# Will this change to a Trainium2 kernel pass its check?

The kernel runs 3 model parts in a row (pe, gru, lumina) on the 8 cores of one Trainium2 chip. It is written with Tile and Bass and kept as a source tree under src/, which a build step joins into one file. The check builds it, runs it in the instruction-level simulator with the race detector on, and compares the outputs with a reference. The source before the change passes.

## The change

~~~diff
--- a/src/common/banks.py
+++ b/src/common/banks.py
@@ -22,7 +22,8 @@
     ("gate_h", (4,), "gru", "gru", ()),
     ("state", (5, 6), "down", "gru", ()),
     ("warm_gru", (7,), "gru", "gru", ()),
-    ("late", (1, 3), "gru", "gru_out", ("gate_rx", "gate_z")),
+    ("shift", (7, 3), "gru", "gru", ("gate_z", "warm_gru")),
+    ("late", (1, 3), "gru", "gru_out", ("gate_rx", "gate_z", "shift")),
     ("norm_x", (0, 2), "gru_out", "l_in", ()),
     ("rows1_late", (5,), "gru_out", "l_in", ()),
     ("angles", (7,), "l_in", "l_in", ()),
--- a/src/common/consts.py
+++ b/src/common/consts.py
@@ -6,6 +6,7 @@
     ("k_minus", 1024, (P, P), BF, "start", "end"),
     ("k_neghalf", 3200, (P, 1), F32, "start", "end"),
     ("k_eps", 3232, (P, 2), F32, "start", "end"),
+    ("k_32th", 3968, (P, 1), BF, "start", "end"),
 )
 EPS_COLS = (1e-5, 1e-6)
 def tables():
@@ -23,6 +24,7 @@
     batch.load(nc.scalar, sb.k_mats[:, :, :].rearrange("p a b -> p (a b)"), packed[:, :])
     batch.load(nc.scalar, sb.k_minus[:, :], minus[:, :])
     nc.gpsimd.memset(sb.k_neghalf[:, :], -0.5)
+    nc.gpsimd.memset(sb.k_32th[:, :], 1 / 32)
     for i, eps in enumerate(EPS_COLS):
         inst = nc.gpsimd.memset(sb.k_eps[:, i : i + 1], eps)
     k.pool.chain(inst)
--- a/src/gru/layer.py
+++ b/src/gru/layer.py
@@ -19,9 +19,13 @@
         if c == 0:
             state.first(self.k, self.g, self.small, self.blank)
         self.last = mark
-def run(k, entry, start):
+def run(k, entry, start, fold):
     g, late = entry.g, output.Output(k, 2, 1, banks.of("late"))
-    steps.run(k, g, entry.last, {0: start, steps.STEPS - 1: late.seed})
+    def seed():
+        k.pe.after(k.act, fold.rows)
+        late.seed()
+    fills = {s: fold.scale for s in range(1, 5)} | {5: fold.keep_shift}
+    steps.run(k, g, entry.last, {0: start, 4: fold.shift, 5: seed}, fills)
     tables.use(k, tables.ATTENTION)
     return g, late
 def early_rows(k, g):
--- a/src/gru/plan.py
+++ b/src/gru/plan.py
@@ -21,6 +21,6 @@
     ("g_n", A0 + 27392, (P, 192), F32, "gru", "gru"),
     ("g_t", A0 + 28160, (P, 192), F32, "gru", "gru"),
     ("g_y1", W_DN + 16384, (P, 2, 768), BF, "gru", "l_wo"),
-    ("g_yT", W_DN + 19456, (P, 6, 64), BF, "gru", "l_wo"),
+    ("g_yT", A0 + 17664, (P, 6, 64), BF, "gru", "l_wo"),
 )
 
--- a/src/gru/steps.py
+++ b/src/gru/steps.py
@@ -41,7 +41,7 @@
     for call in pieces[KC + 1 :]:
         call()
     return [*marks, of_state(k, g, s, "z", z, False)]
-def gates(k, g, s, marks):
+def gates(k, g, s, marks, fill):
     nc, sb = k.nc, k.sb
     rx, z, h = sb.bank(BANKS_RX[s // 2 % 2]), sb.bank(BANKS_Z[s // 2 % 2]), sb.bank(BANK_H)
     k.act.after(k.pe, marks[0])
@@ -50,6 +50,7 @@
     k.dve.after(k.pe, marks[1])
     k.dve.chain(nc.vector.tensor_mul(sb.g_t[:, :], sb.g_r[:, :], h[:, 0:EACH]))
     g.added[s] = k.dve.mark(nc.vector.tensor_add(sb.g_t[:, :], sb.g_t[:, :], rx[:, EACH : 2 * EACH]))
+    fill()
     k.act.after(k.pe, marks[2])
     k.act.after(k.dve, g.read.get(s - 1))
     sig_z = k.act.mark(nc.scalar.activation(out=sb.g_z[:, :], in_=z[:, 0:EACH], func=ACT.Sigmoid))
@@ -60,21 +61,21 @@
     zh = k.dve.mark(state.old(k, sb.g_zhb[:, :]))
     k.dve.after(k.act, tanh)
     return zh, k.dve.mark(state.minus_new(k, sb.g_nub[:, :]))
-def run(k, g, y_last, calls):
+def run(k, g, y_last, calls, fills):
     sb = k.sb
     for i in range(2):
         k.stream.wait(k.pe, f"g_w_in{i}")
     k.pe.after(k.dve, y_last)
     pieces = []
     for s in range(STEPS):
-        zh, new = gates(k, g, s, products(k, g, s))
+        zh, new = gates(k, g, s, products(k, g, s), fills.get(s, lambda: None))
         if s % 2 == 0 and s + 2 < STEPS:
             pieces = pair_pieces(k, s // 2 + 1)
         ahead, behind = FILL[s % 2]
         for call in pieces[:ahead]:
             call()
-        if not pieces:
-            warm(k, BANK_SPARE, 3 if s + 1 < STEPS else 2)
+        if s + 1 == STEPS:
+            warm(k, BANK_SPARE, 2)
         if s in calls:
             calls[s]()
         state.turn(k, g, s + 1, zh, new, lambda: state.old(k, sb.g_zh[:, :]))
--- a/src/lumina/config.py
+++ b/src/lumina/config.py
@@ -8,6 +8,5 @@
 EPS = 1e-6
 SCALE = 0.125
 GRU_WIDTH = 768
-ORDER = tuple(range(12))
 SHIFT_A, GAIN_A, GATE_A, SHIFT_M, GAIN_M, GATE_M = range(6)
 
--- a/src/lumina/enter.py
+++ b/src/lumina/enter.py
@@ -1,8 +1,8 @@
 from src.common import banks, consts, norm, rope
 from src.common.lines import Batch
 from src.common.names import ACT, ALU, P
-from src.lumina import load, mod
-from src.lumina.config import EPS, GRU_WIDTH, ORDER, OWN, SHIFT_A, XC
+from src.lumina import load
+from src.lumina.config import EPS, GRU_WIDTH, OWN, XC
 BANK_ANGLES, BANKS_NORM = banks.of("angles"), banks.of("norm_x")
 def norm_and_send(k, g, late):
     nc, sb = k.nc, k.sb
@@ -39,17 +39,8 @@
     return angles.copied
 def blank(k):
     nc, sb = k.nc, k.sb
-    nc.vector.memset(sb.l_qa[64:128, :, :], 0.0)
-    nc.vector.memset(sb.l_ka[64:128, :, :], 1.0)
-    return k.dve.mark(nc.vector.memset(sb.l_va[:, :, :, :], 1.0))
-def spread(k, gains):
-    sb, marks = k.sb, []
-    k.act.after(k.dve, gains)
-    k.dve.after(k.dve, gains)
-    for i, c in enumerate(ORDER):
-        dst = sb.l_hT[:, c].rearrange("p (r t) -> p r t", t=32)
-        line = (k.dve, k.act, k.dve)[i % 3]
-        k.x.arrived(line, "nall")
-        marks.append((line, norm.affine(k, line, dst, sb.l_nall[:, :, c % XC], sb.l_g1[:, c : c + 1], mod.vector(k, SHIFT_A, c))))
-    return marks
+    k.pool.after(k.pe, k.down_done)
+    nc.gpsimd.memset(sb.l_qa[64:128, :, :], 0.0)
+    k.pool.chain(nc.gpsimd.memset(sb.l_ka[64:128, :, :], 1.0))
+    return k.pool.mark(nc.gpsimd.memset(sb.l_va[:, :, :, :], 1.0))
 
--- /dev/null
+++ b/src/lumina/fold.py
@@ -0,0 +1,51 @@
+from src.common import banks
+from src.common.names import ACT, ALU, P
+from src.lumina.config import KC, SHIFT_A, XC
+BANKS_SHIFT = banks.of("shift")
+PARTS = ((0, 384), (384, 192))
+class Fold:
+    def __init__(self, k):
+        self.k, self.scaled, self.folded, self.rows = k, [], [], 0
+        sb = k.sb
+        self.first = (sb.l_f0, sb.l_f1, sb.l_f2, sb.l_f3, sb.l_f4, sb.l_f5)
+    def ready(self, line):
+        for i in range(5):
+            self.k.stream.wait(line, f"l_qkv{i}")
+        line.after(self.k.dve, self.k.gains)
+    def scale(self):
+        k, c = self.k, len(self.scaled)
+        self.ready(k.act)
+        inst = k.nc.scalar.activation(out=self.first[c][:, :], in_=k.sb.l_w_qkv[:, c], func=ACT.Copy, scale=k.sb.l_g1[:, c : c + 1])
+        self.scaled.append(k.act.mark(inst))
+    def shift(self):
+        k, sb = self.k, self.k.sb
+        self.ready(k.pe)
+        for c in range(KC):
+            j = c % 4
+            lhs = sb.l_sh[:, c : c + 1].broadcast_to([P, 32])
+            for bank, (at, n) in zip(BANKS_SHIFT, PARTS):
+                out = sb.bank(bank)[32 * j : 32 * j + 32, 0:n]
+                inst = k.nc.tensor.matmul(out, lhsT=lhs, rhs=sb.l_w_qkv[:, c, at : at + n], start=c < 4, stop=c >= KC - 4, skip_group_check=True)
+        self.shifted = k.pe.mark(inst)
+    def keep_shift(self):
+        k = self.k
+        k.act.after(k.pe, self.shifted)
+        for bank, (at, n) in zip(BANKS_SHIFT, PARTS):
+            self.rows = k.act.mark(k.nc.scalar.copy(k.sb.l_brow[:, at : at + n], k.sb.bank(bank)[:, 0:n]))
+    def weights(self):
+        k, sb = self.k, self.k.sb
+        k.dve.after(k.pe, self.shifted)
+        for c in range(XC):
+            k.dve.after(k.act, self.scaled[c])
+            w = sb.l_w_qkv
+            inst = k.nc.vector.scalar_tensor_tensor(
+                out=w[:, c], in0=w[:, c + XC], scalar=sb.l_g1[:, c + XC : c + XC + 1], in1=self.first[c][:, :], op0=ALU.mult, op1=ALU.add
+            )
+            self.folded.append(k.dve.mark(inst))
+    def seed(self, out, at, n, turned):
+        k, sb = self.k, self.k.sb
+        k.pe.after(k.act, self.rows)
+        rows, by = sb.l_brow[:, at : at + n], sb.k_32th[:, :].broadcast_to([P, out.shape[1] if turned else P])
+        lhs, rhs = (rows, by) if turned else (by, rows)
+        k.nc.tensor.matmul(out, lhsT=lhs, rhs=rhs, start=True, stop=False, skip_group_check=True)
+
--- a/src/lumina/layer.py
+++ b/src/lumina/layer.py
@@ -1,4 +1,4 @@
-from src.lumina import attention, enter, load, mod, output, project
+from src.lumina import attention, enter, load, output, project
 def prefetch_early(k):
     for key, out, in_ in load.projection_weights(k):
         k.stream.push(key, out, in_, [(k.pe, k.up_done[7])])
@@ -10,8 +10,8 @@
         self.batch, self.mark = enter.load_angles(k), None
     def make(self, k):
         self.mark = enter.tables(k, self.batch)
-def project_heads(k, angles, ones):
-    return project.run(k, enter.spread(k, mod.gains(k)), angles, ones)
+def project_heads(k, fold, angles, ones):
+    return project.run(k, fold, angles, ones)
 def weigh_heads(k, turns, v):
     output.partials(k, attention.run(k, turns, v))
 def middle(k, x):
--- a/src/lumina/mod.py
+++ b/src/lumina/mod.py
@@ -1,6 +1,6 @@
 from src.common import banks, vectors
 from src.common.names import ACT, P
-from src.lumina.config import GAIN_A, GAIN_M, KC
+from src.lumina.config import GAIN_A, GAIN_M, KC, SHIFT_A
 BANK = banks.of("mod")
 def vector(k, which, c=0, count=1):
     at = KC * which + c
@@ -39,6 +39,7 @@
 def gains(k):
     nc, sb = k.nc, k.sb
     k.x.arrived(k.dve, "mod")
+    nc.vector.tensor_copy(sb.l_sh[:, :], vector(k, SHIFT_A, 0, KC))
     nc.vector.tensor_scalar_add(sb.l_g1[:, :], vector(k, GAIN_A, 0, KC), 1.0)
     return k.dve.mark(nc.vector.tensor_scalar_add(sb.l_g2[:, :], vector(k, GAIN_M, 0, KC), 1.0))
 
--- a/src/lumina/plan.py
+++ b/src/lumina/plan.py
@@ -1,5 +1,5 @@
 from src.common.names import BF, F32, P
-from src.pe.plan import A0
+from src.pe.plan import A0, W_DN
 W0 = 68608
 V0 = 4096
 L0, L1 = A0, A0 + 29184 + 18048
@@ -24,7 +24,15 @@
     ("l_cx", L0 + 1920, (P, 6, 32), F32, "l_in", "l_in"),
     ("l_sqx", L0 + 2688, (P, 6, 32), BF, "l_in", "l_in"),
     ("l_rx", L0 + 3072, (P, 2, 32), F32, "l_in", "l_in"),
-    ("l_nall", L0 + 7680, (P, 8, 6, 32), BF, "up", "l_in"),
+    ("l_nall", L0 + 7680, (P, 8, 6, 32), BF, "up", "l_qkv"),
+    ("l_sh", 3936, (P, 12), BF, "start", "end"),
+    ("l_brow", W0 + 22272, (P, 576), BF, "gru", "l_qkv"),
+    ("l_f0", L0 + 5120, (P, 576), F32, "gru", "l_in"),
+    ("l_f1", L0 + 10752, (P, 576), F32, "gru", "l_in"),
+    ("l_f2", L0 + 13056, (P, 576), F32, "gru", "l_in"),
+    ("l_f3", L0 + 15360, (P, 576), F32, "gru", "l_in"),
+    ("l_f4", L0 + 52480, (P, 576), F32, "gru", "l_in"),
+    ("l_f5", W0 + 19968, (P, 576), F32, "gru", "l_in"),
     ("l_xT", L1, (P, 6, 32), BF, "l_in", "l_wo"),
     ("l_angx", W0 + 84480, (P, 8, 2, 32, 2), BF, "gru", "l_in"),
     ("l_angn", W0 + 86528, (P, 2, 2, 32), BF, "gru", "l_in"),
@@ -32,16 +40,15 @@
     ("l_sinT", W0 + 87296, (P, 256), BF, "gru", "l_qkv"),
     ("l_recv", V0, (P, 8, 384), BF, "l_in", "l_down"),
     ("l_h2all", V0 + 6144, (P, 8, 12, 32), BF, "l_in", "l_ff"),
-    ("l_hT", V0 + 12288, (P, 12, 256), BF, "l_in", "l_qkv"),
     ("l_sq", V0 + 18432, (P, 3, 256), BF, "l_qkv", "l_qkv"),
     ("l_rs", V0 + 19968, (P, 3, 256), F32, "l_qkv", "l_qkv"),
     ("l_ln", V0 + 23040, (P, 3, 256), F32, "l_qkv", "l_qkv"),
     ("l_qg", V0 + 26112, (P, 3, 256), BF, "l_qkv", "l_qkv"),
     ("l_t1", V0 + 27648, (P, 3, 256), BF, "l_qkv", "l_qkv"),
     ("l_t2", V0 + 29184, (P, 3, 256), BF, "l_qkv", "l_qkv"),
-    ("l_qa", V0 + 30720, (P, 3, 256), BF, "l_in", "l_att"),
-    ("l_ka", V0 + 32256, (P, 3, 256), BF, "l_in", "l_att"),
-    ("l_va", V0 + 33792, (P, 2, 3, 128), BF, "l_in", "l_att"),
+    ("l_qa", W_DN + 19456, (P, 3, 256), BF, "gru", "l_att"),
+    ("l_ka", W_DN + 20992, (P, 3, 256), BF, "gru", "l_att"),
+    ("l_va", W_DN + 22528, (P, 2, 3, 128), BF, "gru", "l_att"),
     ("l_PT", V0 + 35328, (P, 3, 2, 256), BF, "l_att", "l_att"),
     ("l_lnr", V0 + 38400, (P, 2, 256), F32, "l_att", "l_att"),
     ("l_rl", V0 + 40448, (P, 2, 256), F32, "l_att", "l_att"),
--- a/src/lumina/project.py
+++ b/src/lumina/project.py
@@ -1,8 +1,7 @@
 from src.common import banks, consts, norm, rope, vectors
 from src.common.names import ACT, ALU, P
-from src.lumina.config import EPS, KC, ORDER, TOKENS
+from src.lumina.config import EPS, TOKENS, XC
 BANKS, BANKS_MEAN, BANKS_V = banks.of("pack"), banks.of("mean"), banks.of("l_v")
-LOADS = (("l_qkv0",), ("l_qkv1",), ("l_qkv2", "l_qkv3"))
 def packs(sb):
     low, high = slice(0, 64), slice(64, 128)
     return (
@@ -10,14 +9,17 @@
         ("lumina_gk", [(low, sb.l_ka[0:64, 0]), (high, sb.l_ka[0:64, 1])]),
         ("lumina_gqk", [(low, sb.l_qa[0:64, 2]), (high, sb.l_ka[0:64, 2])]),
     )
-def product(k, i, h):
+def seed(k, fold):
+    for i in range(3):
+        fold.seed(k.sb.bank(BANKS[i])[:, 0:TOKENS], i * P, P, True)
+    for t in range(2):
+        fold.seed(k.sb.bank(BANKS_V[t])[:, 0:192], 384, 192, False)
+def product(k, i, fold):
     nc, sb = k.nc, k.sb
     ps = sb.bank(BANKS[i])[:, 0:TOKENS]
-    for key in LOADS[i]:
-        k.stream.wait(k.pe, key)
-    for j, c in enumerate(ORDER):
-        k.pe.after(*h[j])
-        inst = nc.tensor.matmul(ps, lhsT=sb.l_w_qkv[:, c, i * P : (i + 1) * P], rhs=sb.l_hT[:, c], start=(j == 0), stop=(j == KC - 1))
+    for c in range(XC):
+        k.pe.after(k.dve, fold.folded[c])
+        inst = nc.tensor.matmul(ps, lhsT=sb.l_w_qkv[:, c, i * P : (i + 1) * P], rhs=sb.l_nall[:, :, c], start=False, stop=(c == XC - 1), skip_group_check=True)
     raw = k.pe.mark(inst)
     k.act.after(k.pe, raw)
     return raw, k.act.mark(nc.scalar.activation(out=sb.l_sq[:, i], in_=ps, func=ACT.Square))
@@ -30,33 +32,36 @@
     k.dve.after(k.pe, raw)
     k.dve.after(k.act, m)
     return k.dve.mark(nc.vector.scalar_tensor_tensor(out=sb.l_qg[:, i], in0=sb.bank(BANKS[i])[:, 0:TOKENS], scalar=vectors.col(k, gain), in1=sb.l_rs[:, i], op0=ALU.mult, op1=ALU.mult))
-def values(k, t, h):
+def values(k, t):
     nc, sb = k.nc, k.sb
     ps = sb.bank(BANKS_V[t])[:, 0:192]
-    k.stream.wait(k.pe, "l_qkv4")
-    for c in range(KC):
-        inst = nc.tensor.matmul(ps, lhsT=sb.l_hT[:, c, t * P : (t + 1) * P], rhs=sb.l_w_qkv[:, c, 384:576], start=(c == 0), stop=(c == KC - 1))
+    for c in range(XC):
+        for i in range(4):
+            rows = ps[32 * i : 32 * i + 32]
+            inst = nc.tensor.matmul(rows, lhsT=sb.l_nall[:, 4 * t + i, c], rhs=sb.l_w_qkv[:, c, 384:576], start=False, stop=(c == XC - 1), skip_group_check=True)
     k.act.after(k.pe, k.pe.mark(inst))
     for head in range(3):
         at = 64 * (head % 2)
         inst = nc.scalar.copy(sb.l_va[:, t, head, at : at + 64], ps[:, 64 * head : 64 * head + 64])
     return k.act.mark(inst)
-def run(k, h, tables, ones):
+def run(k, fold, tables, ones):
     sb = k.sb
     raws, squares, turns = {}, {}, {}
     plan = packs(sb)
     k.pe.after(k.act, tables)
-    raws[0], squares[0] = product(k, 0, h)
-    raws[1], squares[1] = product(k, 1, h)
+    seed(k, fold)
+    k.x.arrived(k.pe, "nall")
+    raws[0], squares[0] = product(k, 0, fold)
+    raws[1], squares[1] = product(k, 1, fold)
     normed = {0: head_norm(k, 0, raws[0], squares[0], plan[0][0])}
-    raws[2], squares[2] = product(k, 2, h)
+    raws[2], squares[2] = product(k, 2, fold)
     normed[1] = head_norm(k, 1, raws[1], squares[1], plan[1][0])
-    k.act.after(k.dve, ones)
-    values(k, 0, h)
+    k.act.after(k.pool, ones)
+    values(k, 0)
     normed[2] = head_norm(k, 2, raws[2], squares[2], plan[2][0])
     for i in range(3):
         if i == 1:
-            v = values(k, 1, h)
+            v = values(k, 1)
         k.dve.after(k.act, tables)
         turns[i] = rope.rotate(k, sb.l_qg[:, i], (k.dve, normed[i]), TOKENS, sb.l_cosT[:, :], sb.l_sinT[:, :], BANKS[i], (k.dve, normed[i]), sb.l_t1[:, i], sb.l_t2[:, i], plan[i][1])
     return turns, v
--- a/src/main.py
+++ b/src/main.py
@@ -17,6 +17,7 @@
         self.pool, self.sp = Line(tc, nc.gpsimd, "pool"), Line(tc, nc.sync, "sp")
         self.stream, self.x = Stream(tc, self.sp), Exchange(tc, nc)
         self.up_done, self.wo_done, self.down_done, self.cols, self.mod, self.norms, self.send_free = {}, 0, 0, 0, 0, None, 0
+        self.gains = 0
         self.sb = Arena(tc.nc, [*consts.ROWS, *vectors.ROWS, *pe_plan.ROWS, *gru_plan.ROWS, *lumina_plan.ROWS])
         consts.name_matrices(self.sb)
 def input_shard_spec():
--- a/src/pe/layer.py
+++ b/src/pe/layer.py
@@ -60,6 +60,7 @@
         k.x.departed(line, k.x.sent)
     gru_layer.prefetch(k)
     lumina_layer.prefetch_early(k)
+    k.gains = mod.gains(k)
     entry = gru_layer.Entry(k, gru_layer.small_loads(k, [(k.pe, k.wo_done)]))
     return mlp.down(k, act, x2_mark, entry.chunk), entry
 
--- a/src/schedule.py
+++ b/src/schedule.py
@@ -5,7 +5,7 @@
 from src.common.warm import warm
 from src.gru import layer as gru
 from src.gru.output import rows as rows_of
-from src.lumina import enter, plan
+from src.lumina import enter, fold, plan
 from src.lumina import layer as lumina
 from src.lumina import mlp as mlp_of_lumina
 from src.pe import layer as pe
@@ -18,10 +18,12 @@
     y0, y1, y2 = Rows(k, "y0", 160, 1024), Rows(k, "y1", 96, 768), Rows(k, "y2", 32, 1536)
     with passage(k, "trunk", plan.trunk_use(sb.rows), (), (y0, y1)):
         y, entry = pe.run(k)
-        angles = lumina.Angles(k)
-        g, late = gru.run(k, entry, lambda: lumina.prefetch_late(k))
+        angles, ones, folded = lumina.Angles(k), enter.blank(k), fold.Fold(k)
+        g, late = gru.run(k, entry, lambda: lumina.prefetch_late(k), folded)
         x = enter.norm_and_send(k, g, late)
-        ones = enter.blank(k)
+        folded.scale()
+        folded.scale()
+        folded.weights()
         last = rows_of(k, sb.l_xT[:, :, :], (k.dve, x), banks.of("rows1_late"), sb.g_y1[:, 1], k.act)
         wide, narrow = mlp.rows(k, y)
         k.pe.after(k.dve, narrow)
@@ -29,7 +31,7 @@
         k.x.arrived(k.pool, "nall")
         y0.send(k, 0, 128, sb.pe_y0n[:, 0], (k.act, wide))
         y0.send(k, 128, 32, sb.pe_y0n[0:32, 1], (k.dve, narrow))
-        turns, v = lumina.project_heads(k, angles.mark, ones)
+        turns, v = lumina.project_heads(k, folded, angles.mark, ones)
         y1.send(k, 64, 32, sb.g_y1[0:32, 1], (k.act, last))
         y1.send(k, 0, 64, sb.g_y1[0:64, 0], gru.early_rows(k, g))
     with passage(k, "heads", plan.HEADS_USE):
~~~

## Review

The diff to src/lumina/plan.py gives offsets relative to A0, W_DN and W0 = 68608, with stage names as lifetimes; l_qa now starts at W_DN + 19456. What value does A0 have, where is W_DN, and which pe tiles live near those offsets and until which stage?

~~~text
$ cat -n src/pe/plan.py | sed -n '1,45p'
1	from src.common.names import BF, F32, P
2	W_QKV, W_O, W_UP, W_DN, A0 = 4096, 10240, 26624, 92160, 157696
3	X_TILES = W_DN + 45056
4	DN_HEAD = 16
5	ROWS = (
6	    ("w_qkv", W_QKV, (P, 3, 8, P), BF, "start", "qkv"),
7	    ("w_o", W_O, (P, 8, 1024), BF, "start", "wo"),
8	    ("w_up", W_UP, (P, 8, 8, 512), BF, "start", "up"),
9	    ("w_dn", W_DN, (P, DN_HEAD, 1024), BF, "start", "down"),
10	    ("w_dn_tail", W_DN + DN_HEAD * 2048, (P, 32 - DN_HEAD, 1024), BF, "att", "down"),
11	    ("pe_x", X_TILES, (P, 10, 1024), BF, "start", "qkv"),
12	    ("pe_hT", A0, (P, 8, 1280), BF, "start", "qkv"),
13	    ("pe_hn", W_DN + 32768, (P, 4, 1024), BF, "start", "qkv"),
14	    ("pe_qb", A0 + 24576, (P, 2, 512), BF, "start", "qkv"),
15	    ("pe_t1", A0 + 26624, (P, 2, 512), BF, "start", "qkv"),
16	    ("pe_t2", W_DN + 40960, (P, 2, 512), BF, "start", "qkv"),
17	    ("pe_cvb", A0 + 28672, (P, P), F32, "start", "qkv"),
18	    ("pe_qa", A0 + 29184, (P, 2, 1280), BF, "start", "att"),
19	    ("pe_ka", A0 + 34304, (P, 2, 1280), BF, "start", "att"),
20	    ("pe_va", A0 + 39424, (P, 10, 256), BF, "start", "att"),
21	    ("pe_cosT", A0 + 44544, (P, 1280), BF, "start", "qkv"),
22	    ("pe_sinT", A0 + 47104, (P, 1280), BF, "start", "qkv"),
23	    ("pe_mixall", A0 + 49664, (P, 8, 160), BF, "start", "wo"),
24	    ("v_bqkv", A0 + 53504, (1, 3, P), BF, "start", "qkv"),
25	    ("pe_angn", A0 + 52224, (P, 2, 10, 32), BF, "start", "qkv"),
26	    ("pe_angx", W_DN + 43008, (P, 8, 2, 32, 2), BF, "start", "qkv"),
27	    ("pe_PT0", A0, (P, 10, 512), BF, "att", "att"),
28	    ("pe_PT1", A0 + 10240, (P, 10, 512), BF, "att", "att"),
29	    ("pe_m2", A0 + 20480, (P, 2, 4, 2), F32, "att", "att"),
30	    ("pe_m1", A0 + 20608, (P, 2, 4), BF, "att", "att"),
31	    ("pe_ln", A0 + 20672, (P, 512), F32, "att", "att"),
32	    ("pe_rl", A0 + 22720, (P, 512), F32, "att", "att"),
33	    ("pe_mix", A0 + 24768, (P, 8, 160), BF, "att", "wo"),
34	    ("pe_xo", A0 + 44544, (P, 2, 1024), BF, "att", "att"),
35	    ("pe_xT", A0 + 52224, (P, 8, 160), BF, "att", "wo"),
36	    ("pe_x2", A0, (P, 8, 160), F32, "wo", "down"),
37	    ("pe_x2b", A0 + 5120, (P, 8, 160), BF, "wo", "wo"),
38	    ("pe_c", A0 + 7680, (P, 8, 160), F32, "wo", "wo"),
39	    ("pe_sq", A0 + 12800, (P, 8, 160), BF, "wo", "wo"),
40	    ("pe_h2", A0 + 15360, (P, 8, 160), BF, "wo", "up"),
41	    ("pe_rstd", A0 + 17920, (P, 2, 160), F32, "wo", "wo"),
42	    ("pe_hid", A0 + 29184, (P, 32, 160), BF, "up", "down"),
43	    ("pe_y0", A0 + 19200, (P, 8, 160), BF, "down", "l_in"),
44	    ("pe_y0n", A0 + 21760, (P, 2, 1024), BF, "down", "l_qkv"),
45	)
~~~

The diff adds a bank row named shift with banks 7 and 3 that lists gate_z and warm_gru, and the row late now lists shift. What do the bank rows hold before the change, and what checks or fails there?

~~~text
$ cat -n src/common/banks.py | sed -n '1,59p'
1	from src.common.stages import STAGES
2	ROWS = (
3	    ("tile", (0, 1), "start", "qkv", ()),
4	    ("q", (2,), "start", "qkv", ()),
5	    ("k", (3,), "start", "qkv", ()),
6	    ("pair", (4, 5), "start", "qkv", ()),
7	    ("v", (6,), "start", "qkv", ()),
8	    ("spare", (7,), "start", "qkv", ()),
9	    ("max", (0, 1, 2, 3), "qkv", "att", ("tile", "q", "k")),
10	    ("score", (4, 5), "att", "att", ()),
11	    ("out", (6, 7), "att", "att", ()),
12	    ("own", (2, 3), "wo", "wo", ()),
13	    ("wo", (0, 1, 2, 3), "wo", "wo", ("own",)),
14	    ("norm", (4, 5), "wo", "wo", ()),
15	    ("mod", (7,), "wo", "up", ()),
16	    ("warm_wo", (6,), "wo", "wo", ()),
17	    ("up", (0, 1, 2, 3, 6, 7, 4, 5), "up", "up", ("mod",)),
18	    ("down", (0, 1, 2, 3), "down", "down", ()),
19	    ("rows0", (4, 7), "gru_out", "gru_out", ()),
20	    ("gate_rx", (0, 1), "gru", "gru", ()),
21	    ("gate_z", (2, 3), "gru", "gru", ()),
22	    ("gate_h", (4,), "gru", "gru", ()),
23	    ("state", (5, 6), "down", "gru", ()),
24	    ("warm_gru", (7,), "gru", "gru", ()),
25	    ("late", (1, 3), "gru", "gru_out", ("gate_rx", "gate_z")),
26	    ("norm_x", (0, 2), "gru_out", "l_in", ()),
27	    ("rows1_late", (5,), "gru_out", "l_in", ()),
28	    ("angles", (7,), "l_in", "l_in", ()),
29	    ("pack", (0, 1, 2), "l_qkv", "l_qkv", ()),
30	    ("mean", (3, 4, 5), "l_qkv", "l_qkv", ()),
31	    ("rows1_early", (3, 4), "l_qkv", "l_qkv", ("mean",)),
32	    ("l_v", (6, 7), "l_qkv", "l_qkv", ()),
33	    ("l_score", (0, 1, 2), "l_att", "l_att", ()),
34	    ("l_max", (3, 4, 5), "l_att", "l_att", ()),
35	    ("l_out", (3, 4, 5), "l_att", "l_att", ("l_max",)),
36	    ("l_row", (6, 7), "l_att", "l_att", ()),
37	    ("warm_att", (7,), "l_att", "l_att", ("l_row",)),
38	    ("part", (0, 1, 2, 6), "l_wo", "l_wo", ()),
39	    ("sum", (7, 0), "l_wo", "l_wo", ("part",)),
40	    ("l_norm", (3, 4), "l_wo", "l_wo", ()),
41	    ("warm_wo2", (5,), "l_wo", "l_wo", ()),
42	    ("gate", (0, 2), "l_ff", "l_ff", ()),
43	    ("gated", (1, 6), "l_ff", "l_ff", ()),
44	    ("part2", (3, 4, 5, 7), "l_down", "l_down", ()),
45	    ("sum2", (0, 6), "l_down", "l_down", ()),
46	    ("rows2", (1, 2), "l_down", "l_down", ()),
47	)
48	def checked(rows):
49	    stage, table = STAGES.index, {}
50	    for i, (name, banks, first, last, _) in enumerate(rows):
51	        for other, others, a, b, _ in rows[:i]:
52	            meet = stage(first) <= stage(b) and stage(a) <= stage(last) and set(banks) & set(others)
53	            assert not meet or other in rows[i][4], (other, name)
54	        table[name] = banks
55	    return table
56	TABLE = checked(ROWS)
57	def of(name):
58	    banks = TABLE[name]
59	    return banks[0] if len(banks) == 1 else banks
~~~

The bank rows assert overlap by stage only, so order inside stage gru is unguarded; bank 7 is both warm_gru and shift, bank 3 both gate_z and shift. In what order do products, fill, warm, calls and turn run in steps.py?

~~~text
$ cat -n src/gru/steps.py | sed -n '1,80p'
1	from src.common import banks
2	from src.common.names import ACT
3	from src.common.warm import warm
4	from src.gru import state
5	from src.gru.config import EACH, FIRST_BLOCK, GROUPS, KC, SEQ, STEPS
6	BANKS_RX, BANKS_Z, BANK_H, BANK_SPARE = banks.of("gate_rx"), banks.of("gate_z"), banks.of("gate_h"), banks.of("warm_gru")
7	GATES = {"r": slice(0, 1), "z": slice(1, 2), "n": slice(2, 3), "r n": slice(0, 3, 2)}
8	FILL = ((5, 1), (7, 1))
9	class Steps:
10	    def __init__(self):
11	        self.heads, self.tails, self.state, self.read, self.added = {}, {}, {}, {}, {}
12	def by_gate(k, lhs, rows, gates, out, start, stop):
13	    cols = GATES[gates]
14	    n = EACH * len(range(3)[cols])
15	    gate = rows.rearrange("p (g n) -> p g n", g=3)
16	    for j in range(GROUPS):
17	        rhs = gate[:, cols, EACH * j : EACH * (j + 1)]
18	        inst = k.nc.tensor.matmul(out[32 * j : 32 * j + 32, 0:n], lhsT=lhs, rhs=rhs, start=start, stop=stop, skip_group_check=True)
19	    return inst
20	def input_pieces(k, pair, gates, out):
21	    sb, x0 = k.sb, SEQ * (FIRST_BLOCK + 2 * pair)
22	    calls = [lambda c=c: by_gate(k, sb.pe_y0[:, c, x0 : x0 + 2 * SEQ], sb.g_w_in[:, c], gates, out, c == 0, False) for c in range(KC)]
23	    return [*calls, lambda: by_gate(k, sb.k_ones[0:1, 0:32], sb.g_b_in[:, :], gates, out, False, True)]
24	def pair_pieces(k, pair):
25	    rx, z = input_pieces(k, pair, "r n", k.sb.bank(BANKS_RX[pair % 2])), input_pieces(k, pair, "z", k.sb.bank(BANKS_Z[pair % 2]))
26	    return [*rx, z[0], z[-1], *z[1:-1]]
27	def of_state(k, g, s, gate, out, start):
28	    for c in range(KC):
29	        k.pe.after(k.act if c < 4 else k.dve, (g.heads if c < 4 else g.tails)[s])
30	        inst = by_gate(k, k.sb.g_hT[:, c, s], k.sb.g_w_back[:, c], gate, out, start and c == 0, c == KC - 1)
31	    return k.pe.mark(inst)
32	def products(k, g, s):
33	    sb, pair = k.sb, s // 2
34	    rx, z, h = sb.bank(BANKS_RX[pair % 2]), sb.bank(BANKS_Z[pair % 2]), sb.bank(BANK_H)
35	    pieces = pair_pieces(k, 0) if s == 0 else []
36	    for call in pieces[: KC + 1]:
37	        call()
38	    for i in range(8):
39	        k.stream.wait(k.pe, f"g_w_back{i}")
40	    marks = [of_state(k, g, s, "r", rx, False), of_state(k, g, s, "n", h, s % 2 == 0)]
41	    for call in pieces[KC + 1 :]:
42	        call()
43	    return [*marks, of_state(k, g, s, "z", z, False)]
44	def gates(k, g, s, marks):
45	    nc, sb = k.nc, k.sb
46	    rx, z, h = sb.bank(BANKS_RX[s // 2 % 2]), sb.bank(BANKS_Z[s // 2 % 2]), sb.bank(BANK_H)
47	    k.act.after(k.pe, marks[0])
48	    sig_r = k.act.mark(nc.scalar.activation(out=sb.g_r[:, :], in_=rx[:, 0:EACH], func=ACT.Sigmoid))
49	    k.dve.after(k.act, sig_r)
50	    k.dve.after(k.pe, marks[1])
51	    k.dve.chain(nc.vector.tensor_mul(sb.g_t[:, :], sb.g_r[:, :], h[:, 0:EACH]))
52	    g.added[s] = k.dve.mark(nc.vector.tensor_add(sb.g_t[:, :], sb.g_t[:, :], rx[:, EACH : 2 * EACH]))
53	    k.act.after(k.pe, marks[2])
54	    k.act.after(k.dve, g.read.get(s - 1))
55	    sig_z = k.act.mark(nc.scalar.activation(out=sb.g_z[:, :], in_=z[:, 0:EACH], func=ACT.Sigmoid))
56	    k.act.after(k.dve, g.added[s])
57	    tanh = k.act.mark(nc.scalar.activation(out=sb.g_n[:, :], in_=sb.g_t[:, :], func=ACT.Tanh))
58	    k.dve.after(k.act, sig_z)
59	    k.dve.after(k.dve, g.state[s - 1])
60	    zh = k.dve.mark(state.old(k, sb.g_zhb[:, :]))
61	    k.dve.after(k.act, tanh)
62	    return zh, k.dve.mark(state.minus_new(k, sb.g_nub[:, :]))
63	def run(k, g, y_last, calls):
64	    sb = k.sb
65	    for i in range(2):
66	        k.stream.wait(k.pe, f"g_w_in{i}")
67	    k.pe.after(k.dve, y_last)
68	    pieces = []
69	    for s in range(STEPS):
70	        zh, new = gates(k, g, s, products(k, g, s))
71	        if s % 2 == 0 and s + 2 < STEPS:
72	            pieces = pair_pieces(k, s // 2 + 1)
73	        ahead, behind = FILL[s % 2]
74	        for call in pieces[:ahead]:
75	            call()
76	        if not pieces:
77	            warm(k, BANK_SPARE, 3 if s + 1 < STEPS else 2)
78	        if s in calls:
79	            calls[s]()
80	        state.turn(k, g, s + 1, zh, new, lambda: state.old(k, sb.g_zh[:, :]))
~~~

The bank table lists shift beside warm_gru without any ordering of its own. What does warm write, with which engine, and does it wait for anything?

~~~text
$ grep -rnE . src/common/warm.py
1:def warm(k, bank, count):
2:    rhs = k.sb.k_mats[:, :, :].rearrange("p a b -> p (a b)")
3:    for _ in range(count):
4:        k.nc.tensor.matmul(k.sb.bank(bank), lhsT=k.sb.k_ident[:, :], rhs=rhs, start=True, stop=True)
~~~

Order between engines seems to rest on methods named after, mark and chain, which no printed line defines so far. How do these methods in lines.py turn into waits?

~~~text
$ grep -rnE . src/common/lines.py
1:class Line:
2:    def __init__(self, tc, engine, name):
3:        self.e, self.name = engine, name
4:        self.sem = tc.alloc_semaphore(f"line_{name}")
5:        self.n = 0
6:        self.seen = {}
7:    def mark(self, inst):
8:        inst.then_inc(self.sem, 1)
9:        self.n += 1
10:        return self.n
11:    def chain(self, inst):
12:        value = self.mark(inst)
13:        self.after(self, value)
14:        return value
15:    def after(self, line, value):
16:        if value and self.seen.get(line.name, 0) < value:
17:            self.e.wait_ge(line.sem, value)
18:            self.seen[line.name] = value
19:class Batch:
20:    def __init__(self, tc, name):
21:        self.name, self.sem, self.n = name, tc.alloc_semaphore(f"batch_{name}"), 0
22:    def load(self, engine, out, in_):
23:        engine.dma_start(out=out, in_=in_).then_inc(self.sem, 16)
24:        self.n += 16
25:        return self
26:    def done(self, line):
27:        if line.seen.get(self.name, 0) < self.n:
28:            line.e.wait_ge(self.sem, self.n)
29:            line.seen[self.name] = self.n
~~~

The diff calls state.turn, state.old and state.minus_new after the fills, and no printed line shows their waits. Which engine waits do the state helpers carry at step 5?

~~~text
$ cat -n src/gru/state.py | sed -n '1,49p'
1	from src.common import banks
2	from src.common.names import ALU, P
3	from src.gru.config import EACH, GROUPS, SEQ
4	BANK_A, BANK_B = banks.of("state")
5	SWAP = [(i + 16) % 32 for i in range(32)]
6	def columns(matrix, parity, groups=slice(0, GROUPS)):
7	    return matrix.rearrange("p (j two b) -> p j two b", j=GROUPS, two=2)[:, groups, parity]
8	def turn_part(k, part, matrix, parity, first, last):
9	    nc, rhs = k.nc, columns(matrix, parity)
10	    flags = dict(start=first, stop=last, skip_group_check=True)
11	    a, b = (k.sb.bank(bank)[:, 0 : GROUPS * SEQ] for bank in (BANK_A, BANK_B))
12	    head = k.pe.mark(nc.tensor.matmul(a, lhsT=part[:, 0:P], rhs=rhs, **flags))
13	    return head, k.pe.mark(nc.tensor.matmul(b, lhsT=part[:, EACH - P : EACH], rhs=rhs, **flags))
14	def keep_turned(k, g, s, marks):
15	    nc, sb = k.nc, k.sb
16	    at = SEQ * (s % 2)
17	    dst = sb.g_hT[:, :, s, at : at + SEQ]
18	    a, b = (sb.bank(bank)[:, 0 : GROUPS * SEQ].rearrange("p (j b) -> p j b", b=SEQ) for bank in (BANK_A, BANK_B))
19	    k.act.after(k.pe, marks[0])
20	    g.heads[s] = k.act.mark(nc.scalar.copy(dst[:, 0:4], a))
21	    k.dve.after(k.pe, marks[1])
22	    nc.vector.tensor_copy(dst[0:64, 4:6], b[64:128, 0:GROUPS:2])
23	    g.tails[s] = k.dve.mark(nc.vector.tensor_copy(dst[64:128, 4:6], b[64:128, 1:GROUPS:2]))
24	def first(k, g, small, blank):
25	    small.done(k.dve)
26	    small.done(k.pe)
27	    g.state[-1] = k.dve.mark(k.nc.vector.tensor_copy(k.sb.g_h[:, :], k.sb.g_hb[:, :]))
28	    k.act.after(k.pool, blank)
29	    k.dve.after(k.pool, blank)
30	    keep_turned(k, g, 0, turn_part(k, k.sb.g_hb, k.sb.k_ident, 0, True, True))
31	def blank(k):
32	    return k.pool.chain(k.nc.gpsimd.memset(k.sb.g_hT[:, :, :, :], 0.0))
33	def turn(k, g, s, zh, new, between):
34	    sb, parity = k.sb, (s - 1) % 2
35	    k.pe.after(k.dve, zh)
36	    turn_part(k, sb.g_zhb, sb.k_ident, parity, True, False)
37	    k.pe.after(k.dve, new)
38	    marks = turn_part(k, sb.g_nub, sb.k_minus[:, :], parity, False, True)
39	    between()
40	    keep_turned(k, g, s, marks)
41	def old(k, out):
42	    return k.nc.vector.tensor_mul(out, k.sb.g_z[:, :], k.sb.g_h[:, :])
43	def minus_new(k, out):
44	    return k.nc.vector.scalar_tensor_tensor(out=out, in0=k.sb.g_z[:, :], scalar=1.0, in1=k.sb.g_n[:, :], op0=ALU.subtract, op1=ALU.mult)
45	def keep(k, g, s):
46	    nc, sb = k.nc, k.sb
47	    g.read[s] = k.dve.chain(minus_new(k, sb.g_nu[:, :]))
48	    k.dve.chain(nc.vector.tensor_sub(sb.g_hs[:, :], sb.g_zh[:, :], sb.g_nu[:, :]))
49	    g.state[s] = k.dve.mark(nc.vector.stream_shuffle(sb.g_h[:, :], sb.g_hs[:, :], SWAP))
~~~

Steps.py lines 76 to 80 and warm.py show two bank 7 matmuls at the last step without a wait, while the changed gates have ACT copy bank 7 at step 5. Do the remaining lines of steps.py add a wait or refill pieces?

~~~text
$ cat -n src/gru/steps.py | sed -n '76,87p'
76	        if not pieces:
77	            warm(k, BANK_SPARE, 3 if s + 1 < STEPS else 2)
78	        if s in calls:
79	            calls[s]()
80	        state.turn(k, g, s + 1, zh, new, lambda: state.old(k, sb.g_zh[:, :]))
81	        for call in pieces[ahead : ahead + behind]:
82	            call()
83	        pieces = pieces[ahead + behind :]
84	        if s + 1 < STEPS:
85	            state.keep(k, g, s)
86	    assert not pieces
87	    return g
~~~

The changed layer uses fills for steps 1 to 5 and calls for 0, 4 and 5, which assumes a step count that no line printed so far gives. What are STEPS, KC, EACH and GROUPS in src/gru/config.py?

~~~text
$ grep -rnE . src/gru/config.py
1:STEPS, SEQ, UNITS = 6, 16, 768
2:GROUPS, EACH = 4, 192
3:KC = 6
4:FIRST_BLOCK = 4
5:UNIT_ROWS = tuple((j, 0, 192 * j, 128) for j in range(4)) + tuple((4 + j // 2, 64 * (j % 2), 192 * j + 128, 64) for j in range(4))
~~~

The remaining steps.py lines add no wait of PE. The calls ahead of warm and those behind turn consume 5+1+7+1 = 14 pieces in steps 2 and 3, all of pair 2's, so at step 5 PE reaches warm on bank 7 after products alone. The width that warm writes into bank 7 comes from k_mats, whose shape is not yet printed. What shapes do the rows in src/common/consts.py have?

~~~text
$ grep -rnE . src/common/consts.py
1:import numpy as np
2:import ml_dtypes
3:from src.common.names import ALU, BF, F32, P
4:ROWS = (
5:    ("k_mats", 0, (P, 4, P), BF, "start", "end"),
6:    ("k_minus", 1024, (P, P), BF, "start", "end"),
7:    ("k_neghalf", 3200, (P, 1), F32, "start", "end"),
8:    ("k_eps", 3232, (P, 2), F32, "start", "end"),
9:)
10:EPS_COLS = (1e-5, 1e-6)
11:def tables():
12:    ident, turn, head = np.eye(P), np.zeros((P, P)), np.zeros((P, P))
13:    for i in range(0, P, 2):
14:        turn[i + 1, i], turn[i, i + 1] = -1.0, 1.0
15:    head[:64, :64] = head[64:, 64:] = 1.0 / 64
16:    return np.concatenate([ident, turn, head, np.ones((P, P))], axis=1).astype(ml_dtypes.bfloat16)
17:def name_matrices(sb):
18:    sb.k_ident, sb.k_turn, sb.k_head, sb.k_ones = (sb.k_mats[:, i] for i in range(4))
19:def load(k, batch):
20:    nc, sb = k.nc, k.sb
21:    packed = nc.inline_tensor(tables(), name="const_tables")
22:    minus = nc.inline_tensor((-np.eye(P)).astype(ml_dtypes.bfloat16), name="const_minus")
23:    batch.load(nc.scalar, sb.k_mats[:, :, :].rearrange("p a b -> p (a b)"), packed[:, :])
24:    batch.load(nc.scalar, sb.k_minus[:, :], minus[:, :])
25:    nc.gpsimd.memset(sb.k_neghalf[:, :], -0.5)
26:    for i, eps in enumerate(EPS_COLS):
27:        inst = nc.gpsimd.memset(sb.k_eps[:, i : i + 1], eps)
28:    k.pool.chain(inst)
29:def eps(k, value):
30:    at = EPS_COLS.index(value)
31:    return k.sb.k_eps[:, at : at + 1]
32:def inverse_root(k, x, n, rows=P):
33:    return k.nc.gpsimd.tensor_tensor(out=x, in0=x, in1=k.sb.k_neghalf[0:rows, :].broadcast_to([rows, n]), op=ALU.pow)
~~~

The last-step warm writes a 512-column product into bank 7, as k_mats is P by 4 by P in consts.py. The pool now blanks l_qa, l_ka and l_va after down_done, inside the w_dn bytes from W_DN + 19456 on. Where does src/pe/mlp.py set down_done, and is it set after the last read of w_dn?

~~~text
$ cat -n src/pe/mlp.py | sed -n '1,60p'
1	from src.common import banks, vectors
2	from src.common.names import ACT, ALU, P
3	from src.pe.config import HIDDEN, KC, OWN
4	from src.pe.plan import DN_HEAD
5	HC = HIDDEN // P
6	BANKS, BANKS_DOWN, BANKS_ROWS = banks.of("up"), banks.of("down"), banks.of("rows0")
7	def up(k, ready, busy):
8	    nc, sb = k.nc, k.sb
9	    act = {}
10	    for line, mark in ready:
11	        k.pe.after(line, mark)
12	    for j in range(HC):
13	        ps = sb.bank(BANKS[j % 8])[:, 0:OWN]
14	        if j % 4 == 0:
15	            k.stream.wait(k.pe, f"w_up{j // 4}")
16	        k.pe.after(k.act, act.get(j - 8))
17	        k.pe.after(k.dve, busy[1] if BANKS[j % 8] == busy[0] else None)
18	        for c in range(KC):
19	            inst = nc.tensor.matmul(ps, lhsT=sb.w_up[:, j // 4, c, (j % 4) * P : (j % 4 + 1) * P], rhs=sb.pe_h2[:, c], start=(c == 0), stop=(c == KC - 1))
20	        k.act.after(k.pe, k.pe.mark(inst))
21	        act[j] = k.act.mark(nc.scalar.activation(out=sb.pe_hid[:, j], in_=ps, func=ACT.Gelu_apprx_tanh, bias=vectors.col(k, "pe_b_up", j), scale=1.0))
22	        if j % 4 == 3:
23	            k.up_done[j // 4] = k.pe.n
24	    bias = sb.v_bdls[:, :].unsqueeze(2).broadcast_to([P, KC, OWN])
25	    k.dve.after(*ready[0])
26	    return act, k.dve.mark(nc.vector.tensor_tensor(out=sb.pe_x2[:, :, :], in0=sb.pe_x2[:, :, :], in1=bias, op=ALU.add))
27	def down(k, act, x2_mark, follow):
28	    nc, sb = k.nc, k.sb
29	    y = {}
30	    for m in range(KC):
31	        ps = sb.bank(BANKS_DOWN[m % 4])[:, 0:OWN]
32	        k.pe.after(k.act, act[24 + m % 4])
33	        k.pe.after(k.dve, y.get(m - 4))
34	        for j in range(HC):
35	            if m == 0:
36	                k.pe.after(k.act, act[j])
37	                if j % 4 == 0:
38	                    k.stream.wait(k.pe, f"w_dn{j // 4}")
39	            w = sb.w_dn[:, j] if j < DN_HEAD else sb.w_dn_tail[:, j - DN_HEAD]
40	            inst = nc.tensor.matmul(ps, lhsT=w[:, m * P : (m + 1) * P], rhs=sb.pe_hid[:, j], start=(j == 0), stop=(j == HC - 1))
41	        k.dve.after(k.pe, k.pe.mark(inst))
42	        k.dve.after(k.dve, x2_mark)
43	        y[m] = k.dve.mark(
44	            nc.vector.scalar_tensor_tensor(out=sb.pe_y0[:, m], in0=ps, scalar=vectors.col(k, "pe_ls_m", m), in1=sb.pe_x2[:, m], op0=ALU.mult, op1=ALU.add)
45	        )
46	        follow(m, y[m])
47	    k.down_done = k.pe.n
48	    return y
49	def rows(k, y):
50	    nc, sb = k.nc, k.sb
51	    a, b = sb.bank_bf(BANKS_ROWS[0]), sb.bank_bf(BANKS_ROWS[1])[0:32]
52	    for m in range(KC):
53	        k.pe.after(k.dve, y[m])
54	        nc.tensor.transpose(a[:, m * P : (m + 1) * P], sb.pe_y0[:, m, 0:P], sb.k_ident[:, :])
55	        inst = nc.tensor.transpose(b[:, m * P : (m + 1) * P], sb.pe_y0[:, m, P:OWN], sb.k_ident[:, :])
56	    turned = k.pe.mark(inst)
57	    k.act.after(k.pe, turned)
58	    k.dve.after(k.pe, turned)
59	    wide = k.act.mark(nc.scalar.copy(sb.pe_y0n[:, 0], a))
60	    return wide, k.dve.mark(nc.vector.tensor_copy(sb.pe_y0n[0:32, 1], b))
~~~

Down_done is set after the last product. The changed layer makes seed wait for fold.rows before late.seed, but warm at step 5 stands ahead of it. What does late.seed in src/gru/output.py write?

~~~text
$ cat -n src/gru/output.py | sed -n '1,44p'
1	from src.common.names import P
2	from src.gru.config import FIRST_BLOCK, KC, SEQ
3	PAIR = 2 * SEQ
4	class Output:
5	    def __init__(self, k, first, pairs, banks):
6	        self.k, self.first, self.pairs, self.n, self.each = k, first, pairs, PAIR * pairs, KC // len(banks)
7	        self.banks = [k.sb.bank(bank)[:, 0 : self.each * self.n].rearrange("p (m t) -> p m t", t=self.n) for bank in banks]
8	    def seed(self):
9	        k, sb, x0 = self.k, self.k.sb, SEQ * FIRST_BLOCK + PAIR * self.first
10	        chunk = [self.banks[m // self.each][:, m % self.each] for m in range(KC)]
11	        for m in range(KC):
12	            rhs = sb.pe_y0[:, m, x0 : x0 + self.n]
13	            k.nc.tensor.matmul(chunk[m], lhsT=sb.k_ident[:, :], rhs=rhs, start=m % self.each == 0, stop=False, skip_group_check=True)
14	        for m in range(KC):
15	            lhs = sb.g_b_o[:, m * P : (m + 1) * P]
16	            k.nc.tensor.matmul(chunk[m], lhsT=lhs, rhs=sb.k_ones[0:1, 0 : self.n], start=False, stop=False, skip_group_check=True)
17	        for i in range(8):
18	            k.stream.wait(k.pe, f"g_w_o{i}")
19	    def add(self, g, i):
20	        k, sb = self.k, self.k.sb
21	        last = 2 * (self.first + self.pairs)
22	        for chunks, line, marks in ((range(4), k.act, g.heads), (range(4, KC), k.dve, g.tails)):
23	            k.pe.after(line, marks[last])
24	            for m in range(self.each):
25	                at = (self.each * i + m) * P
26	                for c in chunks:
27	                    lhs = sb.g_w_o[:, c, at : at + P]
28	                    inst = self.product(i, m, lhs, c)
29	        return k.pe.mark(inst)
30	    def product(self, i, m, lhs, c):
31	        out, at = self.banks[i][:, m], 64 * self.first + 48
32	        cols = self.k.sb.g_hT[:, c].rearrange("p s b -> p (s b)")
33	        for pair in range(self.pairs):
34	            rhs = cols[:, at + 64 * pair : at + 64 * pair + PAIR]
35	            inst = self.k.nc.tensor.matmul(out[:, PAIR * pair : PAIR * (pair + 1)], lhsT=lhs, rhs=rhs, start=False, stop=c == KC - 1, skip_group_check=True)
36	        return inst
37	def rows(k, x, mark, bank, out, line):
38	    n = x.shape[2]
39	    ps = k.sb.bank_bf(bank)[0:n, 0 : KC * P]
40	    k.pe.after(*mark)
41	    for m in range(KC):
42	        inst = k.nc.tensor.transpose(ps[:, m * P : (m + 1) * P], x[:, m], k.sb.k_ident[:, :])
43	    line.after(k.pe, k.pe.mark(inst))
44	    return line.mark((k.nc.scalar.copy if line is k.act else k.nc.vector.tensor_copy)(out[0:n], ps))
~~~

The diff wraps late.seed and passes fills from gru/layer.py, whose Entry, early_rows and prefetch have not been printed in full. Do any of these lines hold PE on ACT before warm?

~~~text
$ cat -n src/gru/layer.py | sed -n '1,33p'
1	from src.common import banks, tables
2	from src.common.lines import Batch
3	from src.gru import load, output, state, steps
4	def prefetch(k):
5	    up = k.up_done
6	    for items, mark in ((load.input_weights(k), up[0]), (load.recurrent_weights(k), up[3]), (load.output_weights(k), up[5])):
7	        for key, out, in_ in items:
8	            k.stream.push(key, out, in_, [(k.pe, mark)])
9	def small_loads(k, free):
10	    batch = Batch(k.tc, "gru_small")
11	    for line, mark in free:
12	        k.pool.after(line, mark)
13	    load.small(k, batch)
14	    return batch
15	class Entry:
16	    def __init__(self, k, small):
17	        self.k, self.g, self.small, self.blank = k, steps.Steps(), small, state.blank(k)
18	    def chunk(self, c, mark):
19	        if c == 0:
20	            state.first(self.k, self.g, self.small, self.blank)
21	        self.last = mark
22	def run(k, entry, start):
23	    g, late = entry.g, output.Output(k, 2, 1, banks.of("late"))
24	    steps.run(k, g, entry.last, {0: start, steps.STEPS - 1: late.seed})
25	    tables.use(k, tables.ATTENTION)
26	    return g, late
27	def early_rows(k, g):
28	    sb, (bank, bank_rows) = k.sb, banks.of("rows1_early")
29	    early = output.Output(k, 0, 2, (bank,))
30	    early.seed()
31	    k.act.after(k.pe, early.add(g, 0))
32	    mark = k.act.mark(k.nc.scalar.copy(sb.g_yT[:, :, :], early.banks[0]))
33	    return k.act, output.rows(k, sb.g_yT[:, :, :], (k.act, mark), bank_rows, sb.g_y1[:, 0], k.act)
~~~

The lines of gru/layer.py show no wait of PE on ACT between products and warm. Does the changed kernel report the bank 7 copy and warm as unordered?

## Verdict

1. The change puts shift in banks 7 and 3. PE writes it at step 4; keep_shift lets ACT copy columns 0 to 383 of bank 7 to l_brow at step 5. BANK_SPARE, used by warm, is also bank 7. banks.py accepts this because shift lists warm_gru.
2. Before, bank 7 in stage gru held the warm products, which the printed steps never read.
3. Write side: at step 4 bank 3's earlier reader, sig_z of step 3, precedes zh, and turn makes PE wait for zh. Closed. ACT waits for shifted. Closed.
4. Read side: at step 5 PE runs products, then warm(k, BANK_SPARE, 2), then seed. PE waits for fold.rows inside seed, after warm. Products wait for heads[5] and tails[5], marked in turn of step 4 before the copy; pieces are used up (5+1+7+1 = 14); warm.py has no wait. The zh wait stands in turn, later still. So warm writes 512 columns of bank 7 unordered with ACT's copy. Fires.
5. Bank 3 is reused by late.seed after the rows wait. Closed.
6. SBUF: blank waits for down_done. Closed.
7. Heaviest risk: step 5, a data race.

Forecast: data race.

## The check

~~~text
tile_stack_pe_gru_lumina.py: 47 modules, 1934 lines
E   concourse.bass_interp.WorkerRaceCondition: Worker process crashed during simulation: 1 (exit code 1), 2 (exit code 1), 3 (exit code 1), 4 (exit code 1), 5 (exit code 1), 6 (exit code 1), 7 (exit code 1), 8 (exit code 1)
E   Worker 1 raised bass_rust.PsumBankConflict: PSUM bank conflict (core 0): PE WRITE(psum_banks) and the earlier Activation READ(psum_banks) both use PSUM bank 7, partitions 0-31, and nothing orders them: the earlier instruction is Activation instruction #172 and engine PE is only synchronized with Activation instructions through #170. Two engines may not access one 2048-byte PSUM bank within the same 32-partition quadrant at the same time, reads included and whether or not their bytes overlap (here partitions 0-127 on Activation and 0-127 on PE): the bank is one single-ported RAM per partition and the hardware does not arbitrate. On trn2 the NEFF runs to completion and NRT reports TRAINIUM_NC_ERROR_TYPE_PSUM_COLLISION (NRT_EXEC_COMPLETED_WITH_ERR, code 1004), a colliding read can return corrupted data and a colliding Activation or DVE write is mostly dropped; measured for every pairing of a PE write, an Activation read or write and a DVE read or write in one block, clean across quadrants and across banks. Order the two with a semaphore wait, or put them on different banks. (neuron-
E   Prior Instruction I-3417 : ACT TensorCopy out=[dt.bfloat16@timed_kernel/l_brow_197_set:[[576, 128], [1, 384]]] in=[dt.float32@psum_banks_set+3584:[[4096, 128], [1, 384]]]  update:S[line_act]++1 layer=timed_kernel
E   Current Instruction I-3428 :  PE Matmult out=[dt.float32@psum_banks_set+3584:[[4096, 128], [1, 512]]] in=[dt.bfloat16@timed_kernel/k_mats_101_set:[[512, 128], [1, 512]], dt.bfloat16@timed_kernel/k_mats_101_set:[[512, 128], [1, 128]]] start_tensor_calc=True stop_tensor_calc=True tile_size=(128, 128) tile_position=(0, 0)  layer=timed_kernel
E   Prior READ AP: PhysicalAccessPattern(ap=[[4096, 128], [1, 384]], offset=3584, dtype=dt.float32, dynamic_ap_info=None, memref='psum_banks', memsetref='psum_banks_set', shape_register=None, bass_ap=None)
E   Current WRITE AP: PhysicalAccessPattern(ap=[[4096, 128], [1, 512]], offset=3584, dtype=dt.float32, dynamic_ap_info=None, memref='psum_banks', memsetref='psum_banks_set', shape_register=None, bass_ap=None)
E   Prior Instruction Traceback:
E     File "test_sim_stack_pe_gru_lumina.py", line 1161, in test_tile_stack_pe_gru_lumina
E       _rtest()
E     File "test_sim_stack_pe_gru_lumina.py", line 867, in test_tile_stack_pe_gru_lumina
E       _ret = tile_stack_pe_gru_lumina_kernel(tc, ins, outs)
E     File "src/main.py:36, in tile_stack_pe_gru_lumina_kernel
E       schedule__run(k)
E     File "src/schedule.py:15, in schedule__run
E       schedule__stages(k)
E     File "src/schedule.py:22, in schedule__stages
E       g, late = gru_layer__run(k, entry, lambda: lumina_layer__prefetch_late(k), folded)
E     File "src/gru/layer.py:28, in gru_layer__run
E       gru_steps__run(k, g, entry.last, {0: start, 4: fold.shift, 5: seed}, fills)
E     File "src/gru/steps.py:71, in gru_steps__run
E       zh, new = gru_steps__gates(k, g, s, gru_steps__products(k, g, s), fills.get(s, lambda: None))
E     File "src/gru/steps.py:53, in gru_steps__gates
E       fill()
E     File "src/lumina/fold.py:34, in keep_shift
E       self.rows = k.act.mark(k.nc.scalar.copy(k.sb.l_brow[:, at : at + n], k.sb.bank(bank)[:, 0:n]))
E   Current Instruction Traceback:
E     File "test_sim_stack_pe_gru_lumina.py", line 1161, in test_tile_stack_pe_gru_lumina
E       _rtest()
E     File "test_sim_stack_pe_gru_lumina.py", line 867, in test_tile_stack_pe_gru_lumina
E       _ret = tile_stack_pe_gru_lumina_kernel(tc, ins, outs)
E     File "src/main.py:36, in tile_stack_pe_gru_lumina_kernel
E       schedule__run(k)
E     File "src/schedule.py:15, in schedule__run
E       schedule__stages(k)
E     File "src/schedule.py:22, in schedule__stages
E       g, late = gru_layer__run(k, entry, lambda: lumina_layer__prefetch_late(k), folded)
E     File "src/gru/layer.py:28, in gru_layer__run
E       gru_steps__run(k, g, entry.last, {0: start, 4: fold.shift, 5: seed}, fills)
E     File "src/gru/steps.py:78, in gru_steps__run
E       common_warm__warm(k, gru_steps__BANK_SPARE, 2)
E     File "src/common/warm.py:4, in common_warm__warm
E       k.nc.tensor.matmul(k.sb.bank(bank), lhsT=k.sb.k_ident[:, :], rhs=rhs, start=True, stop=True)
E   (The other workers' errors are in this exception's `raised`, and on stderr.)
1 failed
~~~

## Finding the cause

The check answered that warm and the keep_shift copy on bank 7 are unordered: PE Matmult I-3428 of 512 columns against ACT TensorCopy I-3417 of 384, PE synchronized with Activation through #170 only. Does the check pass when warm stands behind seed, which waits for fold.rows?

The message names PsumBankConflict on bank 7: PE's write by warm (steps.py line 78) meets the earlier Activation read by keep_shift (fold.py line 34), with PE synchronized with Activation through #170 and the read being #172. The change placed shift in banks (7, 3), and BANK_SPARE is warm_gru, also bank 7. At step 5 gates issues keep_shift on ACT, then PE goes from products straight to warm without a wait. The wait for fold.rows stands in seed, called in calls[5] just after warm. Line of the change that set it off: the shift row in banks.py together with the fill of keep_shift at step 5, with PE's wait for the rows in seed, which stands after the warm of the last step.

~~~diff
--- a/src/gru/steps.py
+++ b/src/gru/steps.py
@@ -74,10 +74,10 @@
         ahead, behind = FILL[s % 2]
         for call in pieces[:ahead]:
             call()
+        if s in calls:
+            calls[s]()
         if s + 1 == STEPS:
             warm(k, BANK_SPARE, 2)
-        if s in calls:
-            calls[s]()
         state.turn(k, g, s + 1, zh, new, lambda: state.old(k, sb.g_zh[:, :]))
         for call in pieces[ahead : ahead + behind]:
             call()
~~~

At step 5 seed makes PE wait for fold.rows, the mark of the second copy, before late.seed; warm then follows on the same engine, so the copy of bank 7 precedes its write. The conflict should go away and the check likely passes, with numerical agreement still unseen.

~~~text
tile_stack_pe_gru_lumina.py: 47 modules, 1934 lines
Relative error of output 0 in the simulator: 2.944e-03
Relative error of output 1 in the simulator: 4.073e-03
Relative error of output 2 in the simulator: 4.553e-03
1 passed
~~~

The fix was run again with one part left out at a time (lines of the changed kernel):
- src/gru/steps.py:77: needed; without it: E   AttributeError: 'lumina_fold__Fold' object has no attribute 'shifted'. Did you mean: 'shift'?
- src/gru/steps.py:79: not needed, the check passes without it.

What is left of the fix, which passes:

~~~diff
--- a/src/gru/steps.py
+++ b/src/gru/steps.py
@@ -74,6 +74,8 @@
         ahead, behind = FILL[s % 2]
         for call in pieces[:ahead]:
             call()
+        if s in calls:
+            calls[s]()
         if s + 1 == STEPS:
             warm(k, BANK_SPARE, 2)
         if s in calls:
~~~

## Why

At step 5 of src/gru/steps.py the fill keep_shift (src/lumina/fold.py) has ACT copy columns 0 to 383 of PSUM bank 7 into l_brow. The two matmuls of warm each write 512 columns of that bank, since BANK_SPARE is warm_gru. PE's wait on line_act for fold.rows, in seed of src/gru/layer.py, came after them. The failed run names this pair: the read is Activation instruction #172, and PE was synchronized only through #170. With calls[s] placed ahead of warm the check passed, whether the later calls[s] was removed or kept; no run moved the wait without late.seed's matmuls. In these runs, warm's write to bank 7 failed with PE's wait for ACT's copy of that bank behind it, and held with that wait ahead of it.

Read before the verdict: src/pe/plan.py:1-45, src/common/banks.py:1-59, src/gru/steps.py:1-80, src/gru/state.py:1-49, src/gru/steps.py:76-87, src/pe/mlp.py:1-60, src/gru/output.py:1-44, src/gru/layer.py:1-33.
